# Will this change to a Trainium2 kernel pass its check?

The kernel runs 4 model parts in a row (deberta, vae, musicgen, opt350) on the 8 cores of one Trainium2 chip. It is written with Tile and Bass and kept as a source tree under src/, which a build step joins into one file. The check builds it, runs it in the instruction-level simulator with the race detector on, and compares the outputs with a reference. The source before the change passes.

## The change

~~~diff
--- a/src/common/norm.py
+++ b/src/common/norm.py
@@ -15,13 +15,15 @@
     nc.vector.tensor_scalar(out=out, in0=square, scalar1=1.0 / channels, scalar2=eps, op0=ALU.mult, op1=ALU.add)
     kit.tables.use_ln(nc.scalar.activation(out=out, in_=out, func=ACT.Ln))
     nc.scalar.activation(out=out, in_=out, func=ACT.Exp, scale=-0.5)
-def layer_norm(kit, v, vb, eps, rstd_name, banks):
+def layer_norm(kit, v, vb, eps, rstd_name, banks, work=None):
     nc = kit.nc
     _, kt, n = v.shape
     total = means(kit, vb, banks[0])
     center(kit, v, v, total, slice(0, kt), kt * P)
     nc.scalar.activation(out=vb, in_=v, func=ACT.Square)
     square, rstd = means(kit, vb, banks[1]), kit.new(rstd_name, [n], F32)
+    if work is not None:
+        work(kit)
     inverse_root(kit, rstd[:], square[:], eps, kt * P)
     nc.vector.tensor_tensor(out=v, in0=v, in1=over_tiles(rstd[:], kt), op=ALU.mult)
 def affine(kit, outs, z, params, gain, bias):
--- a/src/deberta/finish.py
+++ b/src/deberta/finish.py
@@ -2,10 +2,10 @@
 from src.common.norm import affine, layer_norm
 from src.common.pe import turn
 from src.deberta import config as c
-def run(kit):
+def run(kit, work):
     nc, par = kit.nc, kit.d_params
     v, vb = kit.kept["d_sum"], kit.kept["d_sumb"]
-    layer_norm(kit, v[:], vb[:], c.EPS, "d_rstd", (0, 1))
+    layer_norm(kit, v[:], vb[:], c.EPS, "d_rstd", (0, 1), work)
     y0T = kit.sb("y0T", [c.KT, c.OWN])
     affine(kit, [y0T], v, par, "g_m", "b_m")
 def by_rows(kit):
--- a/src/musicgen/attend.py
+++ b/src/musicgen/attend.py
@@ -60,21 +60,22 @@
         for m in range(4):
             at = (half + m) * P
             last = chain(nc, acc[:, m, :], [(kit.kept[w][:, r, at : at + P], every[:, r, :]) for r in range(8)])
-            if at == 0:
+            if at == 0 and w == "m_wco":
                 kit.stream.hold(last)
         nc.vector.tensor_tensor(out=x[:, tiles, :], in0=acc[:], in1=x[:, tiles, :], op=ALU.add)
         nc.scalar.copy(xb[:, tiles, :], x[:, tiles, :])
     return x, xb
-def self_attention(kit, *meanwhile):
+def self_attention(kit, work, *meanwhile):
     nc, odd, x, bias = kit.nc, kit.kept["y1odd"], kit.sb("m_x", [c.KT, P], F32), kit.kept["m_bias"]
     cb, sq, rstd = centered(kit, odd, odd)
     qT, kT, v, column = kit.sb("m_qT", [P]), kit.sb("m_kT", [P]), kit.sb("m_v", [P]), kit.sb("m_rcol", [1], F32)
-    q, k = product(kit, "m_wq", cb, 0), product(kit, "m_wk", cb, 1)
+    q, k = product(kit, "m_wq", cb, 5), product(kit, "m_wk", cb, 6)
     spread_root(kit, sq, rstd)
     acc = kit.arena.bank(2, [P + 1], F32, "v")
     chain(nc, acc[:, P : P + 1], [(sq[:, i, :], kit.consts.ones[:, 0:1]) for i in range(4)])
     inverse_root(kit, column[:], acc[:, P : P + 1], c.EPS, 4 * P)
     chain(nc, acc[:, :P], [(cb[:, i % 4, :], kit.kept["m_wv"][:, i, :]) for i in range(c.KT)])
+    work(kit)
     finished(kit, qT, q, rstd, bias[:, 0:1], 0.125)
     finished(kit, kT, k, rstd, bias[:, 1:2], 1.0)
     nc.scalar.activation(out=v[:], in_=acc[:, :P], func=ACT.Copy, scale=column[:])
--- a/src/musicgen/loads.py
+++ b/src/musicgen/loads.py
@@ -15,14 +15,15 @@
         matrix(kit, f"m_w{n}", f"musicgen_w_{n}", c.MT, 128)
     for n in ("q", "k", "v", "cq"):
         matrix(kit, f"m_w{n}", f"musicgen_w_{n}", c.KT, 128)
-    matrix(kit, "m_wo", "musicgen_w_o", c.KT, c.D)
+    matrix(kit, "m_wup", "musicgen_w_up", c.KT, c.HID)
     mask = kit.sb("m_mask", [P], F32)
     kit.nc.gpsimd.memset(mask[:], 0.0)
     kit.nc.gpsimd.affine_select(out=mask[:], in_=mask[:], pattern=[[-1, P]], compare_op=ALU.is_ge, fill=c.MASKED, base=0, channel_multiplier=1)
 def second(kit):
+    matrix(kit, "m_wo", "musicgen_w_o", c.KT, c.D)
+def third(kit):
     matrix(kit, "m_wco", "musicgen_w_co", c.KT, c.D)
-def third(kit):
-    matrix(kit, "m_wup", "musicgen_w_up", c.KT, c.HID)
+def fourth(kit):
     matrix(kit, "m_wdn", "musicgen_w_down", 32, 128)
 def source(kit):
     nc = kit.nc
@@ -37,10 +38,10 @@
     chain(nc, acc[:, 1, :], [(memT[:, k, :], kit.kept["m_wcv"][:, k, :]) for k in range(c.MT)])
     nc.vector.tensor_copy(keys[:], acc[:, 0, :])
     nc.vector.tensor_copy(values[:], acc[:, 1, :])
-def fold(kit):
-    nc, par, bank = kit.nc, kit.m_params, kit.arena.bank
+def biases(kit):
+    nc, par = kit.nc, kit.m_params
     b, bias = kit.sb("m_b16", [3, c.KT]), kit.sb("m_bias", [8], F32)
-    acc = bank(4, [8], F32, "bias")
+    acc = kit.arena.bank(7, [8], F32, "bias")
     for i, n in enumerate(("b_a", "b_c", "b_m")):
         nc.vector.tensor_copy(b[:, i, :], par.cols_of(n))
     for col, (w, at, norm) in enumerate((("q", 0, 0), ("k", 0, 0), ("v", 0, 0), ("cq", 0, 1), *(("up", m * P, 2) for m in range(4)))):
@@ -48,8 +49,9 @@
     nc.vector.tensor_copy(bias[:], acc[:])
     for col in (0, 3):
         nc.vector.tensor_scalar(out=bias[:, col : col + 1], in0=bias[:, col : col + 1], scalar1=0.125, scalar2=None, op0=ALU.mult)
+def gains(kit):
     for w, gain in (("q", "g_a"), ("k", "g_a"), ("v", "g_a"), ("cq", "g_c"), ("up", "g_m")):
         for k in range(c.KT):
             tile = kit.kept[f"m_w{w}"][:, k, :]
-            nc.vector.tensor_scalar(out=tile, in0=tile, scalar1=par.col(gain, k), scalar2=None, op0=ALU.mult)
+            kit.nc.gpsimd.tensor_scalar(out=tile, in0=tile, scalar1=kit.m_params.col(gain, k), scalar2=None, op0=ALU.mult)
 
--- a/src/musicgen/plan.py
+++ b/src/musicgen/plan.py
@@ -6,19 +6,19 @@
     span("m_cols", 4 * 48, "d_tokens", "v_attend"),
     span("m_mask", 512, "d_feed", "m_self"),
     *(span(f"m_w{n}", HEADS, "d_feed", "m_self") for n in "qkv"),
-    span("m_wo", c.KT * ALL, "d_feed", "m_cross"),
+    span("m_wo", c.KT * ALL, "v_conv1", "m_cross"),
     span("m_wcq", HEADS, "d_feed", "m_cross"),
-    span("m_wck", 2 * c.MT * 128, "d_feed", "v_conv2"),
-    span("m_wcv", 2 * c.MT * 128, "d_feed", "v_conv2"),
-    span("m_mem", 2 * c.MEM, "d_feed", "v_conv2"),
-    span("m_memT", 2 * c.MEM, "v_conv2", "v_conv2"),
-    span("m_ckT", 256, "v_conv2", "m_cross"),
-    span("m_cv", 256, "v_conv2", "m_cross"),
-    span("m_wco", c.KT * ALL, "v_conv1", "m_feed"),
-    span("m_wup", 2 * c.KT * c.HID, "v_conv2", "m_feed"),
-    span("m_wdn", 2 * 32 * 128, "v_conv2", "o_merge"),
-    span("m_b16", 64, "v_conv1", "v_attend"),
-    span("m_bias", 32, "v_conv1", "m_feed"),
+    span("m_wck", 2 * c.MT * 128, "d_feed", "m_self"),
+    span("m_wcv", 2 * c.MT * 128, "d_feed", "m_self"),
+    span("m_mem", 2 * c.MEM, "d_feed", "m_self"),
+    span("m_memT", 2 * c.MEM, "m_self", "m_self"),
+    span("m_ckT", 256, "m_self", "m_cross"),
+    span("m_cv", 256, "m_self", "m_cross"),
+    span("m_wco", c.KT * ALL, "v_conv2", "m_feed"),
+    span("m_wup", 2 * c.KT * c.HID, "d_feed", "m_feed"),
+    span("m_wdn", 2 * 32 * 128, "v_attend", "o_merge"),
+    span("m_b16", 64, "d_finish", "v_conv1"),
+    span("m_bias", 32, "d_finish", "m_feed"),
     span("m_x", 2 * ALL, "m_self", "o_merge"),
     span("m_xb", ALL, "m_cross", "m_feed"),
     span("m_c", ALL, "m_self", "m_feed"),
--- a/src/schedule.py
+++ b/src/schedule.py
@@ -38,24 +38,28 @@
     for params in (kit.v_params, kit.m_params, kit.o_params):
         params.turn(7)
 def by_hand(kit):
-    d_finish.run(kit)
-    v_conv.first(kit, v_fold.turn_query_key)
+    d_finish.run(kit, m_loads.biases)
+    v_conv.first(kit, v_fold.wait_1, v_fold.normed_1, v_fold.conv_1)
     m_loads.second(kit)
-    v_conv.second(kit, v_fold.query_key, m_loads.source)
+    v_conv.second(kit, v_fold.wait_2, v_fold.normed_2, v_fold.conv_2)
     m_loads.third(kit)
-    v_mix.run(kit, d_finish.by_rows, v_fold.value_out, m_loads.fold)
+    v_mix.run(kit, v_fold.wait_3, d_finish.by_rows)
     d_finish.send(kit)
     o_loads.first(kit)
+    m_loads.fourth(kit)
     v_attend.run(kit)
-    mixes = m_attend.self_attention(kit, v_finish.run, o_loads.zero_blocks)
+    mixes = m_attend.self_attention(kit, own_output, m_loads.source, o_loads.zero_blocks)
+    mixes = m_attend.cross_attention(kit, mixes, first_cache)
     o_loads.second(kit)
-    mixes = m_attend.cross_attention(kit, mixes, first_cache)
     m_feed.run(kit, mixes, second_cache)
     m_finish.hand_over(kit)
     o_attend.run(kit)
     o_merge.run(kit, m_feed.rest, m_finish.output)
     o_feed.run(kit)
     o_finish.run(kit)
+def own_output(kit):
+    v_attend.own(kit)
+    v_finish.run(kit)
 def first_cache(kit):
     o_loads.turn_cache(kit, 0, 12)
 def second_cache(kit):
@@ -74,6 +78,7 @@
         ):
             step(kit)
         engine = mybir.EngineType
+        m_loads.gains(kit)
         with tc.manual_schedule(engines={engine.PE, engine.DVE, engine.Activation}):
             by_hand(kit)
 
--- a/src/vae/attend.py
+++ b/src/vae/attend.py
@@ -37,7 +37,7 @@
     kit.nc.scalar.copy(pT[:, 4:8, TILES[t]], acc[:, 4:8, :])
 def run(kit):
     nc, bank, vec = kit.nc, kit.arena.bank, kit.kept["v_vec"]
-    hq, x2 = kit.kept["v_hq"], kit.kept["v_x2"]
+    hq = kit.kept["v_hq"]
     qk, row, line = kit.sb("v_qk", [c.CT, Q]), kit.sb("v_row", [Q]), bank(0, [Q], F32, "row")
     chain(nc, line[:1, :], [(kit.kept["v_u"][:, k : k + 1], hq[:, k, :]) for k in range(c.CT)])
     nc.vector.tensor_scalar(out=row[:1, :], in0=line[:1, :], scalar1=vec[:1, 3, 0:1], scalar2=None, op0=ALU.add)
@@ -67,9 +67,13 @@
             at = (2 * half + m) * P
             chain(nc, acc[:, m, :], [(kit.kept["v_hr"][:, t, at : at + P], pT[:, t, :]) for t in range(8)])
         (nc.scalar.copy if half else nc.vector.tensor_copy)(ph[:, 2 * half : 2 * half + 2, :], acc[:])
-    odd, y1T, xb = kit.sb("y1odd", [c.CT, P]), kit.sb("y1T", [c.CT, P]), kit.kept["v_x2all"][:].rearrange("p k r i -> p k (r i)")
     accs = through(kit, kit.kept["v_wvo"], ph, (0, 1))
-    for out, res, cols in ((odd, xb[:, :, c.ODD], TILES[0]), (y1T, x2, TILES[1])):
-        for k in range(c.CT):
-            nc.vector.scalar_tensor_tensor(out=out[:, k, :], in0=accs[k // 2][:, k % 2, cols], scalar=vec[:, 2, k : k + 1], in1=res[:, k, :], op0=ALU.add, op1=ALU.add)
+    residual(kit, kit.sb("y1odd", [c.CT, P]), accs, kit.kept["v_x2all"][:].rearrange("p k r i -> p k (r i)")[:, :, c.ODD], TILES[0])
+    kit.kept["v_accs"] = accs
+def own(kit):
+    residual(kit, kit.sb("y1T", [c.CT, P]), kit.kept["v_accs"], kit.kept["v_x2"], TILES[1])
+def residual(kit, out, accs, res, cols):
+    for k in range(c.CT):
+        kit.nc.vector.scalar_tensor_tensor(out=out[:, k, :], in0=accs[k // 2][:, k % 2, cols], scalar=kit.kept["v_vec"][:, 2, k : k + 1],
+                                           in1=res[:, k, :], op0=ALU.add, op1=ALU.add)
 
--- a/src/vae/conv.py
+++ b/src/vae/conv.py
@@ -1,14 +1,14 @@
 from src.common.kit import ACT, ALU, F32, P
 from src.vae import config as c
 from src.vae.group import scale_shift, silu_wide, statistics
-def spread(kit, x, meanwhile):
+def spread(kit, x, work):
     pay, every = statistics(kit, x), kit.sb("v_all", [8, c.CT, 2], F32)
     kit.exchange.gather(every[: c.GROUPS], pay[: c.GROUPS], "R p c i -> S p R c i")
-    for work in meanwhile:
-        work(kit)
+    work(kit)
     return every
-def convolve(kit, x, w, n, scale, shift, edge):
+def convolve(kit, x, w, n, scale, shift, edge, work):
     accs = [kit.arena.bank(1 + m, [n], F32, "conv") for m in range(c.CT)]
+    work(kit)
     for k in range(c.CT):
         h = silu_wide(kit, x, k, scale, shift, edge)
         for m in range(c.CT):
@@ -16,22 +16,24 @@
                 kit.nc.tensor.matmul(accs[m][:], lhsT=w[:, j, k, m * P : m * P + P], rhs=h[:, j : j + n],
                                      start=k == j == 0, stop=k == c.CT - 1 and j == c.TAPS - 1)
     return accs
-def first(kit, *meanwhile):
+def first(kit, wait, normed, conv):
     nc, par, x = kit.nc, kit.v_params, kit.kept["y0T"][:, 0 : c.CT, :]
     bias = kit.sb("v_b1", [c.CT], F32)
     nc.vector.tensor_tensor(out=bias[:], in0=par.cols_of("b_c1c"), in1=par.cols_of("time"), op=ALU.add)
-    every = spread(kit, x[:, :, c.FIRST], meanwhile)
-    accs = convolve(kit, x[:, :, c.WIDE], kit.kept["v_w1"], 130, *scale_shift(kit, every, "g_r1", "b_r1"), 2)
+    every = spread(kit, x[:, :, c.FIRST], wait)
+    accs = convolve(kit, x[:, :, c.WIDE], kit.kept["v_w1"], 130, *scale_shift(kit, every, "g_r1", "b_r1"), 2, normed)
+    conv(kit)
     y = kit.sb("v_y", [c.CT, 130], F32)
     for m in range(c.CT):
         if m % 2:
             nc.scalar.activation(out=y[:, m, :], in_=accs[m][:], func=ACT.Identity, bias=bias[:, m : m + 1])
         else:
             nc.vector.tensor_scalar(out=y[:, m, :], in0=accs[m][:], scalar1=bias[:, m : m + 1], scalar2=None, op0=ALU.add)
-def second(kit, *meanwhile):
+def second(kit, wait, normed, conv):
     nc, par, y = kit.nc, kit.v_params, kit.kept["v_y"]
-    every = spread(kit, y[:, :, 1:129], meanwhile)
-    accs = convolve(kit, y, kit.kept["v_w2"], P, *scale_shift(kit, every, "g_r2", "b_r2"), 1)
+    every = spread(kit, y[:, :, 1:129], wait)
+    accs = convolve(kit, y, kit.kept["v_w2"], P, *scale_shift(kit, every, "g_r2", "b_r2"), 1, normed)
+    conv(kit)
     x, x2, x2b = kit.kept["y0T"], kit.sb("v_x2", [c.CT, P], F32), kit.sb("v_x2b", [c.CT, P])
     for m in range(c.CT):
         nc.vector.scalar_tensor_tensor(out=x2[:, m, :], in0=accs[m][:], scalar=par.col("b_c2c", m), in1=x[:, m, c.FIRST], op0=ALU.add, op1=ALU.add)
--- a/src/vae/fold.py
+++ b/src/vae/fold.py
@@ -1,45 +1,59 @@
 from src.common.kit import ALU, BF16, F32, P
 from src.common.pe import Evac, chain, turn
 from src.vae import config as c
-BANKS = (5, 6)
-def query_key(kit):
-    evac = Evac(kit, "av")
-    product(kit, kit.sb("v_wqk", [c.CT, c.C]), kit.kept["v_wqT"], kit.kept["v_wkT"], evac)
-    vectors(kit, ((kit.kept["v_wkT"], 0, 0), (kit.kept["v_wqT"], 1, 1)))
-    acc, out = kit.arena.bank(BANKS[1], [1], F32, "bb"), kit.kept["v_vec"]
-    b = kit.kept["v_bias"]
-    chain(kit.nc, acc[:1, :], [(b[:, 0, k : k + 1], b[:, 1, k : k + 1]) for k in range(c.CT)])
-    kit.nc.vector.tensor_copy(out[:1, 3, 0:1], acc[:1, :])
-    kit.nc.vector.tensor_copy(kit.sb("v_u", [c.CT])[:], out[:, 1, :])
-def value_out(kit):
-    turned(kit, "v")
-    product(kit, kit.sb("v_wvo", [c.CT, c.C]), kit.kept["v_wvT"], kit.kept["v_wo"], Evac(kit, "av"))
-    vectors(kit, ((kit.kept["v_wo"], 2, 2),))
-    out = kit.kept["v_vec"]
-    kit.nc.vector.tensor_tensor(out=out[:, 2, :], in0=out[:, 2, :], in1=kit.v_params.cols_of("b_o"), op=ALU.add)
-def turn_query_key(kit):
+BANKS = (5, 6, 7, 5)
+PARTS = {"v_wqk": ("v_wqT", "v_wkT"), "v_wvo": ("v_wvT", "v_wo")}
+def biases(kit):
     b = kit.sb("v_bias", [4, c.CT])
     for i, n in enumerate(("b_q", "b_k", "b_v")):
         kit.nc.vector.tensor_copy(b[:, i, :], kit.v_params.cols_of(n))
-    turned(kit, "q")
-    turned(kit, "k")
-def vectors(kit, which):
-    b, out = kit.kept["v_bias"], kit.sb("v_vec", [4, c.CT], F32)
-    for w, col, to in which:
-        acc = kit.arena.bank(BANKS[0], [c.CT], F32, "vec")
-        for m in range(c.CT):
-            chain(kit.nc, acc[:, m : m + 1], [(w[:, k, m * P : m * P + P], b[:, col, k : k + 1]) for k in range(c.CT)])
-        kit.nc.vector.tensor_copy(out[:, to, :], acc[:])
 def turned(kit, n):
     w, wT, evac = kit.kept[f"v_w{n}"], kit.sb(f"v_w{n}T", [c.CT, c.C]), Evac(kit, "av")
     for o in range(c.CT):
-        acc = kit.arena.bank(BANKS[o % 2], [c.CT, P], BF16, "wT")
+        acc = kit.arena.bank(6 + o % 2, [c.CT, P], BF16, "wT")
         for k in range(c.CT):
             turn(kit, acc[:, k, :], w[:, k, o * P : o * P + P])
         evac.copy(wT[:, o, :], acc[:].rearrange("p k c -> p (k c)"))
-def product(kit, out, aT, b, evac):
-    for m in range(c.CT):
-        acc = kit.arena.bank(BANKS[m % 2], [c.C], F32, "ww")
+def start(kit, name, rows):
+    aT, b = (kit.kept[n] for n in PARTS[name])
+    for m in rows:
+        kit.kept[name, m] = acc = kit.arena.bank(BANKS[m], [c.C], F32, "ww")
         chain(kit.nc, acc[:], [(aT[:, k, m * P : m * P + P], b[:, k, :]) for k in range(c.CT)])
-        evac.copy(out[:, m, :], acc[:])
+def end(kit, name, rows):
+    out = kit.sb(name, [c.CT, c.C])
+    for m in rows:
+        (kit.nc.vector.tensor_copy if m % 2 else kit.nc.scalar.copy)(out[:, m, :], kit.kept[name, m][:])
+def vectors(kit):
+    nc, b, out = kit.nc, kit.kept["v_bias"], kit.sb("v_vec", [4, c.CT], F32)
+    acc = kit.arena.bank(6, [4, c.CT], F32, "vec")
+    for i, (w, col) in enumerate((("v_wkT", 0), ("v_wqT", 1), ("v_wo", 2))):
+        for m in range(c.CT):
+            chain(nc, acc[:, i, m : m + 1], [(kit.kept[w][:, k, m * P : m * P + P], b[:, col, k : k + 1]) for k in range(c.CT)])
+    chain(nc, acc[:1, 3, 0:1], [(b[:, 0, k : k + 1], b[:, 1, k : k + 1]) for k in range(c.CT)])
+    nc.vector.tensor_copy(out[:, 0:3, :], acc[:, 0:3, :])
+    nc.vector.tensor_copy(out[:1, 3, 0:1], acc[:1, 3, 0:1])
+    nc.vector.tensor_tensor(out=out[:, 2, :], in0=out[:, 2, :], in1=kit.v_params.cols_of("b_o"), op=ALU.add)
+    nc.vector.tensor_copy(kit.sb("v_u", [c.CT])[:], out[:, 1, :])
+def wait_1(kit):
+    biases(kit)
+    turned(kit, "q")
+    turned(kit, "k")
+def normed_1(kit):
+    start(kit, "v_wqk", (0, 1))
+def conv_1(kit):
+    start(kit, "v_wqk", (2,))
+def wait_2(kit):
+    end(kit, "v_wqk", (0, 1, 2))
+    start(kit, "v_wqk", (3,))
+    turned(kit, "v")
+    end(kit, "v_wqk", (3,))
+def normed_2(kit):
+    start(kit, "v_wvo", (0, 1))
+def conv_2(kit):
+    start(kit, "v_wvo", (2,))
+def wait_3(kit):
+    end(kit, "v_wvo", (0, 1, 2))
+    start(kit, "v_wvo", (3,))
+    vectors(kit)
+    end(kit, "v_wvo", (3,))
 
--- a/src/vae/plan.py
+++ b/src/vae/plan.py
@@ -11,7 +11,7 @@
     span("v_wqk", W, "v_conv1", "v_attend"),
     span("v_wvo", W, "v_conv1", "v_attend"),
     span("v_bias", 32, "v_conv1", "v_conv2"),
-    span("v_vec", 64, "v_conv1", "v_attend"),
+    span("v_vec", 64, "v_conv1", "m_self"),
     span("v_u", 32, "v_conv1", "v_attend"),
     span("v_stat", 4 * 4 * 6, "v_conv1", "v_mix"),
     span("v_mv", 4 * 4 * 2, "v_conv1", "v_mix"),
@@ -22,7 +22,7 @@
     span("v_total", 32, "v_conv1", "v_mix"),
     span("v_h", 2 * 4 * 132, "v_conv1", "v_conv2"),
     span("v_y", 4 * 4 * 130, "v_conv1", "v_conv2"),
-    span("v_x2", 4 * c.C, "v_conv2", "v_attend"),
+    span("v_x2", 4 * c.C, "v_conv2", "m_self"),
     span("v_x2b", 2 * c.C, "v_conv2", "v_mix"),
     span("v_x2all", 8 * 2 * c.C, "d_feed", "v_attend"),
     span("v_hT", 8 * 2 * c.C, "v_mix", "v_attend"),
@@ -36,7 +36,7 @@
     span("v_p1", 2 * c.N, "v_attend", "v_attend"),
     span("v_pT", 4 * c.N, "v_attend", "v_attend"),
     span("v_ph", 4 * c.C, "v_attend", "v_attend"),
-    span("y1T", 2 * c.C, "v_attend", "m_self"),
+    span("y1T", 2 * c.C, "m_self", "m_self"),
     span("y1odd", 2 * c.C, "v_attend", "m_self"),
     span("y1in", 2 * 7 * c.C, "m_self", "m_cross"),
     span("y1rows", 2 * c.C, "m_self", "m_cross"),
~~~

## Review

In what order do the stages run before the change, and which steps are placed by the scheduler rather than by hand?

~~~text
$ cat -n src/schedule.py | sed -n '1,78p'
1	from contextlib import ExitStack
2	from concourse import mybir
3	from src.common import consts
4	from src.common.arena import Arena
5	from src.common.exchange import Exchange
6	from src.common.kit import Kit
7	from src.common.stream import Stream
8	from src.common.tables import Tables
9	from src.deberta import attend as d_attend
10	from src.deberta import feed as d_feed
11	from src.deberta import finish as d_finish
12	from src.deberta import loads as d_loads
13	from src.deberta import merge as d_merge
14	from src.deberta import plan as d_plan
15	from src.deberta import project as d_project
16	from src.deberta import tokens as d_tokens
17	from src.musicgen import attend as m_attend
18	from src.musicgen import feed as m_feed
19	from src.musicgen import finish as m_finish
20	from src.musicgen import loads as m_loads
21	from src.musicgen import plan as m_plan
22	from src.opt350 import attend as o_attend
23	from src.opt350 import feed as o_feed
24	from src.opt350 import finish as o_finish
25	from src.opt350 import loads as o_loads
26	from src.opt350 import merge as o_merge
27	from src.opt350 import plan as o_plan
28	from src.vae import attend as v_attend
29	from src.vae import conv as v_conv
30	from src.vae import finish as v_finish
31	from src.vae import fold as v_fold
32	from src.vae import loads as v_loads
33	from src.vae import mix as v_mix
34	from src.vae import plan as v_plan
35	def late_consts(kit):
36	    kit.consts.later(kit)
37	def turn_params(kit):
38	    for params in (kit.v_params, kit.m_params, kit.o_params):
39	        params.turn(7)
40	def by_hand(kit):
41	    d_finish.run(kit)
42	    v_conv.first(kit, v_fold.turn_query_key)
43	    m_loads.second(kit)
44	    v_conv.second(kit, v_fold.query_key, m_loads.source)
45	    m_loads.third(kit)
46	    v_mix.run(kit, d_finish.by_rows, v_fold.value_out, m_loads.fold)
47	    d_finish.send(kit)
48	    o_loads.first(kit)
49	    v_attend.run(kit)
50	    mixes = m_attend.self_attention(kit, v_finish.run, o_loads.zero_blocks)
51	    o_loads.second(kit)
52	    mixes = m_attend.cross_attention(kit, mixes, first_cache)
53	    m_feed.run(kit, mixes, second_cache)
54	    m_finish.hand_over(kit)
55	    o_attend.run(kit)
56	    o_merge.run(kit, m_feed.rest, m_finish.output)
57	    o_feed.run(kit)
58	    o_finish.run(kit)
59	def first_cache(kit):
60	    o_loads.turn_cache(kit, 0, 12)
61	def second_cache(kit):
62	    o_loads.turn_cache(kit, 12, 24)
63	def run(tc, ins, outs):
64	    with ExitStack() as stack:
65	        kit = Kit(tc, ins, outs)
66	        kit.arena = Arena(tc, stack, consts.PLAN + d_plan.PLAN + v_plan.PLAN + m_plan.PLAN + o_plan.PLAN)
67	        kit.stream, kit.exchange = Stream(kit), Exchange(kit)
68	        kit.tables = Tables(kit)
69	        kit.tables.ln_exp()
70	        kit.consts = consts.Consts(kit)
71	        for step in (
72	            d_loads.early, d_tokens.run, d_loads.columns, d_loads.late, late_consts, v_loads.params, m_loads.params, o_loads.params,
73	            d_project.run, d_attend.run, d_merge.run, v_loads.weights, m_loads.first, d_feed.run, turn_params,
74	        ):
75	            step(kit)
76	        engine = mybir.EngineType
77	        with tc.manual_schedule(engines={engine.PE, engine.DVE, engine.Activation}):
78	            by_hand(kit)
~~~

The schedule shows m_loads.first before d_feed.run, turn_params next, and by_hand under a manual schedule of PE, DVE and Activation. The MusicGen loads hold matrix, first, source and fold. Which step loads each weight before the change?

~~~text
$ cat -n src/musicgen/loads.py | sed -n '1,54p'
1	from src.common.kit import ALU, BF16, F32, P
2	from src.common.params import Params
3	from src.common.pe import chain, turn
4	from src.musicgen import config as c
5	def params(kit):
6	    rows = [(n, [(0, kit.ins[f"musicgen_{n}"])], 8) for n in ("g_a", "b_a", "g_c", "b_c", "g_m", "b_m")]
7	    kit.m_params = Params(kit, "m", rows, kit.nc.gpsimd)
8	def matrix(kit, tile, name, kt, n):
9	    w = kit.sb(tile, [kt, n])
10	    kit.stream.load(w, (w[:], kit.ins[name].rearrange("(k p) n -> p k n", p=P)))
11	def first(kit):
12	    mem = kit.sb("m_mem", [c.MEM])
13	    kit.stream.load(mem, (mem[:], kit.ins["musicgen_mem"][:, :]))
14	    for n in ("ck", "cv"):
15	        matrix(kit, f"m_w{n}", f"musicgen_w_{n}", c.MT, 128)
16	    for n in ("q", "k", "v", "cq"):
17	        matrix(kit, f"m_w{n}", f"musicgen_w_{n}", c.KT, 128)
18	    matrix(kit, "m_wo", "musicgen_w_o", c.KT, c.D)
19	    mask = kit.sb("m_mask", [P], F32)
20	    kit.nc.gpsimd.memset(mask[:], 0.0)
21	    kit.nc.gpsimd.affine_select(out=mask[:], in_=mask[:], pattern=[[-1, P]], compare_op=ALU.is_ge, fill=c.MASKED, base=0, channel_multiplier=1)
22	def second(kit):
23	    matrix(kit, "m_wco", "musicgen_w_co", c.KT, c.D)
24	def third(kit):
25	    matrix(kit, "m_wup", "musicgen_w_up", c.KT, c.HID)
26	    matrix(kit, "m_wdn", "musicgen_w_down", 32, 128)
27	def source(kit):
28	    nc = kit.nc
29	    mem, memT = kit.kept["m_mem"], kit.sb("m_memT", [c.MT, P])
30	    acc = kit.arena.bank(6, [c.MT, P], BF16, "memT")
31	    for k in range(c.MT):
32	        turn(kit, acc[:, k, :], mem[:, k * P : k * P + P])
33	    nc.scalar.copy(memT[:], acc[:])
34	    keys, values = kit.sb("m_ckT", [P]), kit.sb("m_cv", [P])
35	    acc = kit.arena.bank(7, [2, P], F32, "src")
36	    chain(nc, acc[:, 0, :], [(kit.kept["m_wck"][:, k, :], memT[:, k, :]) for k in range(c.MT)])
37	    chain(nc, acc[:, 1, :], [(memT[:, k, :], kit.kept["m_wcv"][:, k, :]) for k in range(c.MT)])
38	    nc.vector.tensor_copy(keys[:], acc[:, 0, :])
39	    nc.vector.tensor_copy(values[:], acc[:, 1, :])
40	def fold(kit):
41	    nc, par, bank = kit.nc, kit.m_params, kit.arena.bank
42	    b, bias = kit.sb("m_b16", [3, c.KT]), kit.sb("m_bias", [8], F32)
43	    acc = bank(4, [8], F32, "bias")
44	    for i, n in enumerate(("b_a", "b_c", "b_m")):
45	        nc.vector.tensor_copy(b[:, i, :], par.cols_of(n))
46	    for col, (w, at, norm) in enumerate((("q", 0, 0), ("k", 0, 0), ("v", 0, 0), ("cq", 0, 1), *(("up", m * P, 2) for m in range(4)))):
47	        chain(nc, acc[:, col : col + 1], [(kit.kept[f"m_w{w}"][:, k, at : at + P], b[:, norm, k : k + 1]) for k in range(c.KT)])
48	    nc.vector.tensor_copy(bias[:], acc[:])
49	    for col in (0, 3):
50	        nc.vector.tensor_scalar(out=bias[:, col : col + 1], in0=bias[:, col : col + 1], scalar1=0.125, scalar2=None, op0=ALU.mult)
51	    for w, gain in (("q", "g_a"), ("k", "g_a"), ("v", "g_a"), ("cq", "g_c"), ("up", "g_m")):
52	        for k in range(c.KT):
53	            tile = kit.kept[f"m_w{w}"][:, k, :]
54	            nc.vector.tensor_scalar(out=tile, in0=tile, scalar1=par.col(gain, k), scalar2=None, op0=ALU.mult)
~~~

Beside the loads, the MusicGen attention holds the calls that now run between own_output, source and zero_blocks. Which banks and tiles does each part use?

~~~text
$ cat -n src/musicgen/attend.py | sed -n '1,80p'
1	from src.common.kit import ACT, ALU, AxisX, BF16, F32, P
2	from src.common.norm import center, inverse_root, means
3	from src.common.pe import chain, turn
4	from src.musicgen import config as c
5	HEADS = (slice(0, 64), slice(64, 128))
6	def centered(kit, x, xb):
7	    kt = xb.shape[1]
8	    cb, sq, rstd = kit.new("m_c", [kt, P]), kit.new("m_sq", [kt, P]), kit.new("m_rstd", [P], F32)
9	    total, half = means(kit, xb, 3), kt // 2
10	    for tiles in (slice(0, half), slice(half, kt)):
11	        center(kit, cb, x, total, tiles, kt * P)
12	        kit.nc.scalar.activation(out=sq[:, tiles, :], in_=cb[:, tiles, :], func=ACT.Square)
13	    return cb, sq, rstd
14	def spread_root(kit, sq, rstd):
15	    square = means(kit, sq, 3)
16	    inverse_root(kit, rstd[:], square[:], c.EPS, sq.shape[1] * P)
17	def product(kit, w, cb, bank):
18	    acc, kt = kit.arena.bank(bank, [P], F32, "wc"), cb.shape[1]
19	    chain(kit.nc, acc[:], [(kit.kept[w][:, k, :], cb[:, k % kt, :]) for k in range(c.KT)])
20	    return acc
21	def finished(kit, out, acc, rstd, bias, scale):
22	    kit.nc.vector.scalar_tensor_tensor(out=out[:], in0=acc[:], scalar=scale, in1=rstd[:], op0=ALU.mult, op1=ALU.mult)
23	    kit.nc.vector.tensor_scalar(out=out[:], in0=out[:], scalar1=bias, scalar2=None, op0=ALU.add)
24	def heads(kit, qT, kT, v, mask, bias, *meanwhile):
25	    nc, bank = kit.nc, kit.arena.bank
26	    s, p, pT = kit.new("m_s", [2, P], F32), kit.new("m_p", [2, P]), kit.new("m_pT", [2, P])
27	    small, mix, every = kit.new("m_small", [2, 4], F32), kit.new("m_mix", [P]), kit.new("m_all", [8, P])
28	    score = [bank(b, [P], F32, "score") for b in (1, 2)]
29	    for i, rows in enumerate(HEADS):
30	        nc.tensor.matmul(score[i][:], lhsT=qT[rows, :], rhs=kT[rows, :], start=True, stop=True)
31	    for i in (0, 1):
32	        top = small[:, i, 0:1]
33	        if mask is not None:
34	            nc.vector.tensor_tensor_reduce(out=s[:, i, :], in0=score[i][:], in1=mask[:], scale=-1.0, scalar=3.0e38, op0=ALU.add, op1=ALU.min, accum_out=top)
35	            nc.scalar.activation(out=p[:, i, :], in_=s[:, i, :], func=ACT.Exp, scale=-1.0, bias=top, accum_out=small[:, i, 1:2])
36	        else:
37	            nc.vector.tensor_reduce(out=top, in_=score[i][:], axis=AxisX, op=ALU.max, negate=True)
38	            nc.scalar.activation(out=p[:, i, :], in_=score[i][:], func=ACT.Exp, bias=top, accum_out=small[:, i, 1:2])
39	    turned, out = bank(0, [2, P], BF16, "pT"), bank(4, [P], F32, "mix")
40	    for i in (0, 1):
41	        total = small[:, i, 1:2]
42	        nc.vector.reciprocal(total, total)
43	        nc.vector.tensor_scalar(out=p[:, i, :], in0=p[:, i, :], scalar1=total, scalar2=None, op0=ALU.mult)
44	        turn(kit, turned[:, i, :], p[:, i, :])
45	    nc.vector.tensor_copy(pT[:], turned[:])
46	    for i, rows in enumerate(HEADS):
47	        nc.tensor.matmul(out[rows, :], lhsT=v[:, rows], rhs=pT[:, i, :], start=True, stop=True)
48	    if bias is None:
49	        nc.scalar.copy(mix[:], out[:])
50	    else:
51	        nc.scalar.activation(out=mix[:], in_=out[:], func=ACT.Identity, bias=bias)
52	    kit.exchange.gather(every[:], mix[:], "R p i -> S p R i")
53	    for work in meanwhile:
54	        work(kit)
55	    return every
56	def project(kit, every, w):
57	    nc, x, xb = kit.nc, kit.kept["m_x"], kit.new("m_xb", [c.KT, P])
58	    for half in (0, 4):
59	        acc, tiles = kit.arena.bank(1 + half // 4, [4, P], F32, "o"), slice(half, half + 4)
60	        for m in range(4):
61	            at = (half + m) * P
62	            last = chain(nc, acc[:, m, :], [(kit.kept[w][:, r, at : at + P], every[:, r, :]) for r in range(8)])
63	            if at == 0:
64	                kit.stream.hold(last)
65	        nc.vector.tensor_tensor(out=x[:, tiles, :], in0=acc[:], in1=x[:, tiles, :], op=ALU.add)
66	        nc.scalar.copy(xb[:, tiles, :], x[:, tiles, :])
67	    return x, xb
68	def self_attention(kit, *meanwhile):
69	    nc, odd, x, bias = kit.nc, kit.kept["y1odd"], kit.sb("m_x", [c.KT, P], F32), kit.kept["m_bias"]
70	    cb, sq, rstd = centered(kit, odd, odd)
71	    qT, kT, v, column = kit.sb("m_qT", [P]), kit.sb("m_kT", [P]), kit.sb("m_v", [P]), kit.sb("m_rcol", [1], F32)
72	    q, k = product(kit, "m_wq", cb, 0), product(kit, "m_wk", cb, 1)
73	    spread_root(kit, sq, rstd)
74	    acc = kit.arena.bank(2, [P + 1], F32, "v")
75	    chain(nc, acc[:, P : P + 1], [(sq[:, i, :], kit.consts.ones[:, 0:1]) for i in range(4)])
76	    inverse_root(kit, column[:], acc[:, P : P + 1], c.EPS, 4 * P)
77	    chain(nc, acc[:, :P], [(cb[:, i % 4, :], kit.kept["m_wv"][:, i, :]) for i in range(c.KT)])
78	    finished(kit, qT, q, rstd, bias[:, 0:1], 0.125)
79	    finished(kit, kT, k, rstd, bias[:, 1:2], 1.0)
80	    nc.scalar.activation(out=v[:], in_=acc[:, :P], func=ACT.Copy, scale=column[:])
~~~

Beside the MusicGen attention, the VAE attention leaves accs alive over the stage border in the changed kernel. Which banks does through take?

~~~text
$ cat -n src/vae/attend.py | sed -n '1,74p'
1	from src.common.kit import ACT, ALU, AxisX, BF16, F32, P
2	from src.common.pe import chain, turn
3	from src.vae import config as c
4	from src.vae.mix import by_rows
5	Q = 2 * P
6	TILES = (slice(0, P), slice(P, Q))
7	def through(kit, w, x, banks):
8	    out = []
9	    for half, b in enumerate(banks):
10	        acc = kit.arena.bank(b, [2, Q], F32, "wx")
11	        for m in range(2):
12	            at = (2 * half + m) * P
13	            chain(kit.nc, acc[:, m, :], [(w[:, k, at : at + P], x[:, k, :]) for k in range(c.CT)])
14	        out.append(acc)
15	    return out
16	def scores(kit, t, qk, row, b):
17	    score, hT, ones = kit.arena.bank(b, [c.N], F32, "score"), kit.kept["v_hT"], kit.consts.ones
18	    for at in (0, 512):
19	        pairs = [(qk[:, k, TILES[t]], hT[:, k, at : at + 512]) for k in range(c.CT)]
20	        chain(kit.nc, score[:, at : at + 512], pairs + [(row[:1, TILES[t]], ones[:1, 0:1].to_broadcast([1, 512]))])
21	    return score
22	def softmax(kit, t, score):
23	    nc, small, p = kit.nc, kit.sb(f"v_small{t}", [2], F32), kit.sb(f"v_p{t}", [c.N])
24	    top, total = small[:, 0:1], small[:, 1:2]
25	    nc.vector.tensor_reduce(out=top, in_=score[:], axis=AxisX, op=ALU.max)
26	    nc.vector.tensor_scalar(out=top, in0=top, scalar1=-c.SCALE, scalar2=None, op0=ALU.mult)
27	    nc.scalar.activation(out=p[:], in_=score[:], func=ACT.Exp, scale=c.SCALE, bias=top, accum_out=total)
28	    return p, total
29	def scaled(kit, p, total):
30	    kit.nc.vector.reciprocal(total, total)
31	    kit.nc.vector.tensor_scalar(out=p[:], in0=p[:], scalar1=total, scalar2=None, op0=ALU.mult)
32	def turned(kit, t, p, pT, b):
33	    acc = kit.arena.bank(b, [8, P], BF16, "pT")
34	    for i in range(8):
35	        turn(kit, acc[:, i, :], p[:, i * P : i * P + P])
36	    kit.nc.vector.tensor_copy(pT[:, 0:4, TILES[t]], acc[:, 0:4, :])
37	    kit.nc.scalar.copy(pT[:, 4:8, TILES[t]], acc[:, 4:8, :])
38	def run(kit):
39	    nc, bank, vec = kit.nc, kit.arena.bank, kit.kept["v_vec"]
40	    hq, x2 = kit.kept["v_hq"], kit.kept["v_x2"]
41	    qk, row, line = kit.sb("v_qk", [c.CT, Q]), kit.sb("v_row", [Q]), bank(0, [Q], F32, "row")
42	    chain(nc, line[:1, :], [(kit.kept["v_u"][:, k : k + 1], hq[:, k, :]) for k in range(c.CT)])
43	    nc.vector.tensor_scalar(out=row[:1, :], in0=line[:1, :], scalar1=vec[:1, 3, 0:1], scalar2=None, op0=ALU.add)
44	    for half, acc in enumerate(through(kit, kit.kept["v_wqk"], hq, (1, 2))):
45	        for m in range(2):
46	            k = 2 * half + m
47	            if m:
48	                nc.scalar.activation(out=qk[:, k, :], in_=acc[:, m, :], func=ACT.Identity, bias=vec[:, 0, k : k + 1])
49	            else:
50	                nc.vector.tensor_scalar(out=qk[:, k, :], in0=acc[:, m, :], scalar1=vec[:, 0, k : k + 1], scalar2=None, op0=ALU.add)
51	    by_rows(kit, (0, 1))
52	    pT, score = kit.sb("v_pT", [8, Q]), [scores(kit, 0, qk, row, 3)]
53	    p = [softmax(kit, 0, score[0])]
54	    score.append(scores(kit, 1, qk, row, 0))
55	    by_rows(kit, (2, 3))
56	    scaled(kit, *p[0])
57	    p.append(softmax(kit, 1, score[1]))
58	    turned(kit, 0, p[0][0], pT, 5)
59	    by_rows(kit, (4, 5))
60	    scaled(kit, *p[1])
61	    by_rows(kit, (6, 7))
62	    turned(kit, 1, p[1][0], pT, 2)
63	    ph = kit.sb("v_ph", [c.CT, Q])
64	    for half, b in enumerate((3, 4)):
65	        acc = bank(b, [2, Q], F32, "ph")
66	        for m in range(2):
67	            at = (2 * half + m) * P
68	            chain(nc, acc[:, m, :], [(kit.kept["v_hr"][:, t, at : at + P], pT[:, t, :]) for t in range(8)])
69	        (nc.scalar.copy if half else nc.vector.tensor_copy)(ph[:, 2 * half : 2 * half + 2, :], acc[:])
70	    odd, y1T, xb = kit.sb("y1odd", [c.CT, P]), kit.sb("y1T", [c.CT, P]), kit.kept["v_x2all"][:].rearrange("p k r i -> p k (r i)")
71	    accs = through(kit, kit.kept["v_wvo"], ph, (0, 1))
72	    for out, res, cols in ((odd, xb[:, :, c.ODD], TILES[0]), (y1T, x2, TILES[1])):
73	        for k in range(c.CT):
74	            nc.vector.scalar_tensor_tensor(out=out[:, k, :], in0=accs[k // 2][:, k % 2, cols], scalar=vec[:, 2, k : k + 1], in1=res[:, k, :], op0=ALU.add, op1=ALU.add)
~~~

Lines 47 and 54 of src/musicgen/loads.py place fold's bias chain ahead of its gain scaling, while the change calls gains ahead of by_hand and biases inside it; banks 0 and 1 must hold accs until own. Hazards: scaled weights under biases, arena overflow, a bank reused too early, and a blocked sync queue. Which row does Params.col read, and is any gain folded into b?

~~~text
$ cat -n src/common/params.py | sed -n '1,25p'
1	from src.common.kit import BF16, F32, P
2	class Params:
3	    def __init__(self, kit, layer, rows, queue):
4	        self.kit, self.layer, self.at, self.total = kit, layer, {}, sum(n for _, _, n in rows)
5	        assert self.total <= P
6	        self.stack, at = kit.sb(f"{layer}_rows", [P]), 0
7	        for name, parts, n in rows:
8	            for col, src in parts:
9	                width = src.shape[-1] if n == 1 else P
10	                queue.dma_start(out=self.stack[at : at + n, col : col + width], in_=src.rearrange("(r c) -> r c", c=width))
11	            self.at[name] = (at, n)
12	            at += n
13	    def turn(self, bank):
14	        nc, n = self.kit.nc, self.total
15	        flat = self.kit.arena.bank(bank, [P], BF16, "params")
16	        nc.tensor.transpose(flat[:, :n], self.stack[:n, :], self.kit.consts.ident[:n, :n])
17	        self.cols = self.kit.sb(f"{self.layer}_cols", [n], F32)
18	        nc.vector.tensor_copy(self.cols[:], flat[:, :n])
19	    def col(self, name, i=0, rows=slice(0, P)):
20	        at, n = self.at[name]
21	        assert i < n
22	        return self.cols[rows, at + i : at + i + 1]
23	    def cols_of(self, name):
24	        at, n = self.at[name]
25	        return self.cols[:, at : at + n]
~~~

If every MusicGen gain were one in the tested inputs, gains before biases would change nothing; the JAX reference decides what the MusicGen gains and biases are. How does reference.py set g_a, b_a, g_c, b_c, g_m and b_m?

~~~text
$ cat -n reference.py | sed -n '1,80p'
1	"""4 layers in a row; each one after the first takes a block of the output before it, and every output is returned.
2	1. One DeBERTa-style relative bias, base layer on 1280 positions.
3	2. SD-VAE-style 1-D residual block and attention on 1024 positions.
4	3. One MusicGen-small decoder layer on 128 positions, attending to 128 source positions.
5	4. One OPT-350M layer, one new token for each of 24 sequences with a cache of 128.
6	"""
7	import jax
8	import jax.numpy as jnp
9	
10	kernel_name = "stack_deberta_vae_musicgen_opt350"
11	
12	
13	def _draw(key, shape, scale, shift):
14	    return (shift + scale * jax.random.normal(key, shape, jnp.float32)).astype(jnp.bfloat16)
15	
16	
17	def setup_inputs():
18	    ks = jax.random.split(jax.random.key(0), 79)
19	    return {
20	        "deberta_x": _draw(ks[0], (1280, 768), 1.0, 0.0),
21	        "deberta_w_q": _draw(ks[1], (768, 768), 0.04691, 0.0),
22	        "deberta_b_q": _draw(ks[2], (768,), 0.1, 0.0),
23	        "deberta_w_k": _draw(ks[3], (768, 768), 0.04691, 0.0),
24	        "deberta_b_k": _draw(ks[4], (768,), 0.1, 0.0),
25	        "deberta_w_v": _draw(ks[5], (768, 768), 0.036084, 0.0),
26	        "deberta_b_v": _draw(ks[6], (768,), 0.1, 0.0),
27	        "deberta_pos_bias": _draw(ks[7], (12, 2559), 1.0, 0.0),
28	        "deberta_w_o": _draw(ks[8], (768, 768), 0.072169, 0.0),
29	        "deberta_b_o": _draw(ks[9], (768,), 0.1, 0.0),
30	        "deberta_g_a": _draw(ks[10], (768,), 0.1, 1.0),
31	        "deberta_b_a": _draw(ks[11], (768,), 0.1, 0.0),
32	        "deberta_w_up": _draw(ks[12], (768, 3072), 0.036084, 0.0),
33	        "deberta_b_up": _draw(ks[13], (3072,), 0.1, 0.0),
34	        "deberta_w_down": _draw(ks[14], (3072, 768), 0.018042, 0.0),
35	        "deberta_b_down": _draw(ks[15], (768,), 0.1, 0.0),
36	        "deberta_g_m": _draw(ks[16], (768,), 0.1, 1.0),
37	        "deberta_b_m": _draw(ks[17], (768,), 0.1, 0.0),
38	        "vae_g_r1": _draw(ks[20], (512,), 0.1, 1.0),
39	        "vae_b_r1": _draw(ks[21], (512,), 0.1, 0.0),
40	        "vae_w_c1": _draw(ks[22], (3, 512, 512), 0.036084, 0.0),
41	        "vae_b_c1c": _draw(ks[23], (512,), 0.1, 0.0),
42	        "vae_time": _draw(ks[24], (1, 512), 0.5, 0.0),
43	        "vae_g_r2": _draw(ks[25], (512,), 0.1, 1.0),
44	        "vae_b_r2": _draw(ks[26], (512,), 0.1, 0.0),
45	        "vae_w_c2": _draw(ks[27], (3, 512, 512), 0.036084, 0.0),
46	        "vae_b_c2c": _draw(ks[28], (512,), 0.1, 0.0),
47	        "vae_g_at": _draw(ks[29], (512,), 0.1, 1.0),
48	        "vae_b_at": _draw(ks[30], (512,), 0.1, 0.0),
49	        "vae_w_q": _draw(ks[31], (512, 512), 0.057452, 0.0),
50	        "vae_b_q": _draw(ks[32], (512,), 0.1, 0.0),
51	        "vae_w_k": _draw(ks[33], (512, 512), 0.057452, 0.0),
52	        "vae_b_k": _draw(ks[34], (512,), 0.1, 0.0),
53	        "vae_w_v": _draw(ks[35], (512, 512), 0.044194, 0.0),
54	        "vae_b_v": _draw(ks[36], (512,), 0.1, 0.0),
55	        "vae_w_o": _draw(ks[37], (512, 512), 0.088388, 0.0),
56	        "vae_b_o": _draw(ks[38], (512,), 0.1, 0.0),
57	        "musicgen_mem": _draw(ks[41], (128, 768), 1.0, 0.0),
58	        "musicgen_g_a": _draw(ks[42], (1024,), 0.1, 1.0),
59	        "musicgen_b_a": _draw(ks[43], (1024,), 0.1, 0.0),
60	        "musicgen_w_q": _draw(ks[44], (1024, 1024), 0.040625, 0.0),
61	        "musicgen_w_k": _draw(ks[45], (1024, 1024), 0.040625, 0.0),
62	        "musicgen_w_v": _draw(ks[46], (1024, 1024), 0.03125, 0.0),
63	        "musicgen_w_o": _draw(ks[47], (1024, 1024), 0.0625, 0.0),
64	        "musicgen_g_c": _draw(ks[48], (1024,), 0.1, 1.0),
65	        "musicgen_b_c": _draw(ks[49], (1024,), 0.1, 0.0),
66	        "musicgen_w_cq": _draw(ks[50], (1024, 1024), 0.040625, 0.0),
67	        "musicgen_w_ck": _draw(ks[51], (768, 1024), 0.04691, 0.0),
68	        "musicgen_w_cv": _draw(ks[52], (768, 1024), 0.036084, 0.0),
69	        "musicgen_w_co": _draw(ks[53], (1024, 1024), 0.0625, 0.0),
70	        "musicgen_g_m": _draw(ks[54], (1024,), 0.1, 1.0),
71	        "musicgen_b_m": _draw(ks[55], (1024,), 0.1, 0.0),
72	        "musicgen_w_up": _draw(ks[56], (1024, 4096), 0.03125, 0.0),
73	        "musicgen_w_down": _draw(ks[57], (4096, 1024), 0.015625, 0.0),
74	        "opt350_w_q": _draw(ks[60], (1024, 1024), 0.040625, 0.0),
75	        "opt350_b_q": _draw(ks[61], (1024,), 0.1, 0.0),
76	        "opt350_w_k": _draw(ks[62], (1024, 1024), 0.040625, 0.0),
77	        "opt350_b_k": _draw(ks[63], (1024,), 0.1, 0.0),
78	        "opt350_w_v": _draw(ks[64], (1024, 1024), 0.03125, 0.0),
79	        "opt350_b_v": _draw(ks[65], (1024,), 0.1, 0.0),
80	        "opt350_k_past": _draw(ks[66], (24, 16, 128, 64), 1.3, 0.0),
~~~

Lines 58-59, 64 and 70-71 of reference.py draw gains as 1 plus 0.1 times a normal and biases as 0.1 times a normal, so scaled weights give other biases. The rest of reference.py shows the MusicGen norm. How do g and b enter?

~~~text
$ cat -n reference.py | sed -n '120,199p'
120	    c = c - jnp.mean(c, axis=(0, 2), keepdims=True)
121	    h = (c * jax.lax.rsqrt(jnp.mean(c * c, axis=(0, 2), keepdims=True) + 1e-06)).reshape(1024, 512) * g_r1 + b_r1
122	    wide = jnp.pad(jax.nn.silu(h), ((1, 1), (0, 0)))
123	    y = sum(wide[j:j + 1024, :] @ w_c1[j] for j in range(3)) + b_c1c
124	    y = y + time
125	    c = y.reshape(1024, 32, 16)
126	    c = c - jnp.mean(c, axis=(0, 2), keepdims=True)
127	    h = (c * jax.lax.rsqrt(jnp.mean(c * c, axis=(0, 2), keepdims=True) + 1e-06)).reshape(1024, 512) * g_r2 + b_r2
128	    wide = jnp.pad(jax.nn.silu(h), ((1, 1), (0, 0)))
129	    y = sum(wide[j:j + 1024, :] @ w_c2[j] for j in range(3)) + b_c2c
130	    x = x + y
131	    c = x.reshape(1024, 32, 16)
132	    c = c - jnp.mean(c, axis=(0, 2), keepdims=True)
133	    h = (c * jax.lax.rsqrt(jnp.mean(c * c, axis=(0, 2), keepdims=True) + 1e-06)).reshape(1024, 512) * g_at + b_at
134	    q = (h @ w_q + b_q).reshape(1024, 1, 1, 512)
135	    k = (h @ w_k + b_k).reshape(1024, 1, 512)
136	    val = (h @ w_v + b_v).reshape(1024, 1, 512)
137	    s = jnp.einsum("tkge,rke->kgtr", q, k) * 0.044194174
138	    mix = jnp.einsum("kgtr,rke->tkge", jax.nn.softmax(s, axis=-1), val).reshape(1024, 512)
139	    y = mix @ w_o + b_o
140	    x = x + y
141	    return x.astype(jnp.bfloat16)
142	
143	
144	def _musicgen(x, mem, g_a, b_a, w_q, w_k, w_v, w_o, g_c, b_c, w_cq, w_ck, w_cv, w_co, g_m, b_m, w_up, w_down):
145	    x, mem, g_a, b_a, w_q, w_k, w_v, w_o, g_c, b_c, w_cq, w_ck, w_cv, w_co, g_m, b_m, w_up, w_down = (a.astype(jnp.float32) for a in (x, mem, g_a, b_a, w_q, w_k, w_v, w_o, g_c, b_c, w_cq, w_ck, w_cv, w_co, g_m, b_m, w_up, w_down))
146	    h = _ln(x, g_a, b_a, 1e-05)
147	    q = (h @ w_q).reshape(128, 16, 1, 64)
148	    k = (h @ w_k).reshape(128, 16, 64)
149	    val = (h @ w_v).reshape(128, 16, 64)
150	    s = jnp.einsum("tkge,rke->kgtr", q, k) * 0.125
151	    gap = jnp.arange(128)[:, None] - jnp.arange(128)[None, :]
152	    s = jnp.where((gap >= 0), s, -jnp.inf)
153	    mix = jnp.einsum("kgtr,rke->tkge", jax.nn.softmax(s, axis=-1), val).reshape(128, 1024)
154	    y = mix @ w_o
155	    x = x + y
156	    h = _ln(x, g_c, b_c, 1e-05)
157	    q = (h @ w_cq).reshape(128, 16, 1, 64)
158	    k = (mem @ w_ck).reshape(128, 16, 64)
159	    val = (mem @ w_cv).reshape(128, 16, 64)
160	    s = jnp.einsum("tkge,rke->kgtr", q, k) * 0.125
161	    mix = jnp.einsum("kgtr,rke->tkge", jax.nn.softmax(s, axis=-1), val).reshape(128, 1024)
162	    y = mix @ w_co
163	    x = x + y
164	    h = _ln(x, g_m, b_m, 1e-05)
165	    pre = h @ w_up
166	    hid = jax.nn.gelu(pre, approximate=True)
167	    y = hid @ w_down
168	    x = x + y
169	    return x.astype(jnp.bfloat16)
170	
171	
172	def _opt350(x, w_q, b_q, w_k, b_k, w_v, b_v, k_past, v_past, w_o, b_o, g_a, b_a, w_up, b_up, w_down, b_down, g_m, b_m):
173	    x, w_q, b_q, w_k, b_k, w_v, b_v, k_past, v_past, w_o, b_o, g_a, b_a, w_up, b_up, w_down, b_down, g_m, b_m = (a.astype(jnp.float32) for a in (x, w_q, b_q, w_k, b_k, w_v, b_v, k_past, v_past, w_o, b_o, g_a, b_a, w_up, b_up, w_down, b_down, g_m, b_m))
174	    q = (x @ w_q + b_q).reshape(24, 16, 1, 64)
175	    k = (x @ w_k + b_k).reshape(24, 16, 64)
176	    val = (x @ w_v + b_v).reshape(24, 16, 64)
177	    keys = jnp.concatenate([k_past, k[:, :, None, :]], axis=2)
178	    vals = jnp.concatenate([v_past, val[:, :, None, :]], axis=2)
179	    s = jnp.einsum("bkge,bkse->bkgs", q, keys) * 0.125
180	    mix = jnp.einsum("bkgs,bkse->bkge", jax.nn.softmax(s, axis=-1), vals).reshape(24, 1024)
181	    y = mix @ w_o + b_o
182	    x = _ln(x + y, g_a, b_a, 1e-05)
183	    pre = x @ w_up + b_up
184	    hid = jnp.maximum(pre, 0.0)
185	    y = hid @ w_down + b_down
186	    x = _ln(x + y, g_m, b_m, 1e-05)
187	    return x.astype(jnp.bfloat16)
188	
189	
190	def reference(deberta_x, deberta_w_q, deberta_b_q, deberta_w_k, deberta_b_k, deberta_w_v, deberta_b_v, deberta_pos_bias, deberta_w_o, deberta_b_o, deberta_g_a, deberta_b_a, deberta_w_up, deberta_b_up, deberta_w_down, deberta_b_down, deberta_g_m, deberta_b_m, vae_g_r1, vae_b_r1, vae_w_c1, vae_b_c1c, vae_time, vae_g_r2, vae_b_r2, vae_w_c2, vae_b_c2c, vae_g_at, vae_b_at, vae_w_q, vae_b_q, vae_w_k, vae_b_k, vae_w_v, vae_b_v, vae_w_o, vae_b_o, musicgen_mem, musicgen_g_a, musicgen_b_a, musicgen_w_q, musicgen_w_k, musicgen_w_v, musicgen_w_o, musicgen_g_c, musicgen_b_c, musicgen_w_cq, musicgen_w_ck, musicgen_w_cv, musicgen_w_co, musicgen_g_m, musicgen_b_m, musicgen_w_up, musicgen_w_down, opt350_w_q, opt350_b_q, opt350_w_k, opt350_b_k, opt350_w_v, opt350_b_v, opt350_k_past, opt350_v_past, opt350_w_o, opt350_b_o, opt350_g_a, opt350_b_a, opt350_w_up, opt350_b_up, opt350_w_down, opt350_b_down, o
191	    y0 = _deberta(deberta_x, deberta_w_q, deberta_b_q, deberta_w_k, deberta_b_k, deberta_w_v, deberta_b_v, deberta_pos_bias, deberta_w_o, deberta_b_o, deberta_g_a, deberta_b_a, deberta_w_up, deberta_b_up, deberta_w_down, deberta_b_down, deberta_g_m, deberta_b_m)
192	    y1 = _vae(y0[256:, :512], vae_g_r1, vae_b_r1, vae_w_c1, vae_b_c1c, vae_time, vae_g_r2, vae_b_r2, vae_w_c2, vae_b_c2c, vae_g_at, vae_b_at, vae_w_q, vae_b_q, vae_w_k, vae_b_k, vae_w_v, vae_b_v, vae_w_o, vae_b_o)
193	    y2 = _musicgen(jnp.concatenate([y1[1:256:2, :], y1[1:256:2, :512]], axis=1), musicgen_mem, musicgen_g_a, musicgen_b_a, musicgen_w_q, musicgen_w_k, musicgen_w_v, musicgen_w_o, musicgen_g_c, musicgen_b_c, musicgen_w_cq, musicgen_w_ck, musicgen_w_cv, musicgen_w_co, musicgen_g_m, musicgen_b_m, musicgen_w_up, musicgen_w_down)
194	    y3 = _opt350(y2[104:, :1024], opt350_w_q, opt350_b_q, opt350_w_k, opt350_b_k, opt350_w_v, opt350_b_v, opt350_k_past, opt350_v_past, opt350_w_o, opt350_b_o, opt350_g_a, opt350_b_a, opt350_w_up, opt350_b_up, opt350_w_down, opt350_b_down, opt350_g_m, opt350_b_m)
195	    return y0, y1, y2, y3
~~~

The folds now leave banks 5, 6 and 7 unread across statistics. Which banks do the group statistics and scale_shift take?

~~~text
$ cat -n src/vae/group.py | sed -n '1,45p'
1	from src.common.consts import rsqrt
2	from src.common.kit import ACT, ALU, AxisX, F32
3	from src.vae import config as c
4	def statistics(kit, x):
5	    nc = kit.nc
6	    st, mv, pay = kit.sb("v_stat", [c.CT, 6], F32), kit.sb("v_mv", [c.CT, 2], F32), kit.sb("v_pay", [c.CT, 2], F32)
7	    for k in range(c.CT):
8	        nc.vector.bn_stats(out=st[:, k, :], in_=x[:, k, :])
9	        nc.vector.bn_aggr(out=mv[:, k, :], in_=st[:, k, :])
10	    sq = kit.sb("v_norm", [8, c.CT], F32)
11	    nc.vector.tensor_tensor(out=sq[:, 0, :], in0=mv[:, :, 0], in1=mv[:, :, 0], op=ALU.mult)
12	    nc.vector.tensor_tensor(out=mv[:, :, 1], in0=sq[:, 0, :], in1=mv[:, :, 1], op=ALU.add)
13	    acc = kit.arena.bank(0, [c.CT, 2], F32, "gsum")
14	    nc.tensor.matmul(acc[: c.GROUPS], lhsT=kit.consts.to_group[:, : c.GROUPS], rhs=mv[:], start=True, stop=True)
15	    nc.vector.tensor_copy(pay[: c.GROUPS], acc[: c.GROUPS])
16	    return pay
17	def scale_shift(kit, every, gain, bias, by_ln=False):
18	    nc, par = kit.nc, kit.v_params
19	    acc, ms = kit.arena.bank(0, [8, 2 * c.CT], F32, "gn"), kit.sb("v_total", [c.CT, 2], F32)
20	    last = nc.tensor.matmul(acc[:], lhsT=kit.consts.from_group[: c.GROUPS, :], rhs=every[: c.GROUPS].rearrange("p r c i -> p r (c i)"), start=True, stop=True)
21	    kit.stream.hold(last)
22	    flat = ms[:].rearrange("p c i -> p (c i)")
23	    nc.vector.tensor_reduce(out=flat, in_=acc[:].rearrange("p r c -> p c r"), axis=AxisX, op=ALU.add)
24	    nc.vector.tensor_scalar(out=flat, in0=flat, scalar1=1.0 / c.SHARE, scalar2=None, op0=ALU.mult)
25	    t = kit.sb("v_norm", [8, c.CT], F32)
26	    sq, var, scale, shift = (t[:, i, :] for i in range(4))
27	    mean = ms[:, :, 0]
28	    nc.vector.tensor_tensor(out=sq, in0=mean, in1=mean, op=ALU.mult)
29	    nc.vector.scalar_tensor_tensor(out=var, in0=ms[:, :, 1], scalar=c.EPS, in1=sq, op0=ALU.add, op1=ALU.subtract)
30	    if by_ln:
31	        kit.tables.use_ln(nc.scalar.activation(out=var, in_=var, func=ACT.Ln))
32	        nc.scalar.activation(out=var, in_=var, func=ACT.Exp, scale=-0.5)
33	    else:
34	        rsqrt(kit, var, var)
35	    nc.vector.tensor_tensor(out=scale, in0=var, in1=par.cols_of(gain), op=ALU.mult)
36	    nc.vector.tensor_tensor(out=sq, in0=mean, in1=scale, op=ALU.mult)
37	    nc.vector.tensor_tensor(out=shift, in0=par.cols_of(bias), in1=sq, op=ALU.subtract)
38	    return scale, shift
39	def silu_wide(kit, x, k, scale, shift, edge):
40	    nc, n = kit.nc, x.shape[-1]
41	    h = kit.sb("v_h", [c.CT, 132])[:, k, :n]
42	    nc.scalar.activation(out=h, in_=x[:, k, :], func=ACT.Silu, scale=scale[:, k : k + 1], bias=shift[:, k : k + 1])
43	    for cols, flag in ((h[:, 0:edge], "low"), (h[:, n - edge : n], "high")):
44	        nc.vector.tensor_scalar(out=cols, in0=cols, scalar1=kit.consts.inner[flag], scalar2=None, op0=ALU.mult)
45	    return h
~~~

Group code takes bank 0 alone in lines 13 and 19; that keeps banks 5 to 7 for the folds in those lines. The size of the bias fault against the tolerance is open. Which library lines set a tolerance?

~~~text
$ grep -rnE 'rtol|atol|vtol|resid_var|assert_close|allclose' lib/concourse
(library or docs, not printed)
~~~

The grep pointed to lib/concourse/test_utils.py lines 54 to 88 for the comparison. What default limits does assert_close take?

~~~text
$ cat -n lib/concourse/test_utils.py | sed -n '18,92p'
(library or docs, not printed)
~~~

Lines 22 to 89 of test_utils.py show a default residual-variance limit of 1e-4, then an elementwise fallback of 1e-6; whether the check keeps these defaults was not shown. Which docs lines say whether a read traced after a write in another engine follows that write?

~~~text
$ grep -rnE 'traced order|trace order|manual_schedule\(|earlier in the trace|traced earlier|written earlier' docs
(library or docs, not printed)
~~~

Beside the ordering search, the folds now index kit.kept by a pair and call kit.sb after their parts, and biases reads kit.kept for m_wup. What do kept, sb and new do in src/common/kit.py?

~~~text
$ cat -n src/common/kit.py | sed -n '1,29p'
1	from concourse import bass, mybir
2	BF16, F32 = mybir.dt.bfloat16, mybir.dt.float32
3	ACT = mybir.ActivationFunctionType
4	ALU = mybir.AluOpType
5	P = 128
6	CORES = 8
7	GROUPS = [list(range(CORES))]
8	ds = bass.ds
9	AxisX = mybir.AxisListType.X
10	class Place:
11	    def __init__(self, nc):
12	        self.engines, self.held = {"sp": nc.sync, "pool": nc.gpsimd, "dve": nc.vector}, {}
13	    def load(self, engine):
14	        if engine not in self.held:
15	            self.held[engine] = self.engines[engine].partition_id()
16	        return self.held[engine]
17	class Kit:
18	    def __init__(self, tc, ins, outs):
19	        self.tc, self.nc, self.ins, self.outs = tc, tc.nc, ins, outs
20	        self.pid = Place(tc.nc)
21	        self.arena = self.stream = self.exchange = self.consts = self.tables = None
22	        self.kept = {}
23	    def sb(self, name, shape, dtype=BF16):
24	        if name not in self.kept:
25	            self.kept[name] = self.arena.sbuf(name, shape, dtype)
26	        return self.kept[name]
27	    def new(self, name, shape, dtype=BF16):
28	        self.kept[name] = self.arena.sbuf(name, shape, dtype)
29	        return self.kept[name]
~~~

The docs lines say that inside a manual_schedule region each listed engine issues in written order, while Tile still puts in the waits for the data; sb keeps one tile per name. The shown lines give no tolerance for the check itself. Do the outputs still match the reference?

## Verdict

1. The change splits fold. Before, src/musicgen/loads.py line 47 multiplied b by the raw weights on the PE, and line 54 scaled those weights afterwards.
2. Now run emits gains before manual_schedule and by_hand, and biases runs inside d_finish.run. Both use the same kept tiles, so Tile's data waits order the scaling first.
3. The reference (lines 146 to 165) gives (xhat * g + b) @ W, so the bias must be b @ W. The kernel now forms b @ (g * W). Params.cols_of returns plain b, and reference.py lines 58, 64 and 70 draw g around 1 with scale 0.1, so the fault is not zero. It reaches q, k, v, cq and up, hence y2 and likely y3.
4. The default residual-variance limit is 1e-4; the fault is likely near or above it. The limit of the check was not seen, so this stays the main doubt.
5. PSUM: statistics and scale_shift use bank 0 (group.py lines 13, 19), convolve banks 1 to 4, folds 5 to 7. Accs in banks 0 and 1 survive self_attention up to own, which uses 2, 3, 5 and 6.
6. Open: full arena placement was not worked through; overflow is unlikely, since m_wo leaves d_feed where m_wup enters. Blocking of the sync queue or gpsimd was not closed; a deadlock or race there looks less likely.

Forecast: wrong values.

## The check

~~~text
tile_stack_deberta_vae_musicgen_opt350.py: 46 modules, 1609 lines
Relative error of output 0 in the simulator: 2.747e-03
Relative error of output 1 in the simulator: 3.805e-03
Relative error of output 2 in the simulator: 1.098e-02
Relative error of output 3 in the simulator: 2.172e-02
E   AssertionError: relative error 2.172133e-02 > 2e-2 in output 3
E   assert 0.021721333295454243 < 0.02
1 failed
~~~

## Finding the cause

The run answered the open question: output 3 has a relative error of 2.172e-02 against the limit 2e-2, and output 2 has 1.098e-02, while no race or deadlock is reported. This patch moves gains behind d_finish.run, where biases reads the raw weights. Do the errors of outputs 2 and 3 fall below the limit?

The message names output 3, whose relative error of 2.172e-02 exceeds 2e-2. The change called m_loads.gains in run of src/schedule.py ahead of the manual_schedule region, while biases runs later, inside d_finish.run. Gains rewrites m_wq, m_wk, m_wv, m_wcq and m_wup in place, and biases then reads those same kept tiles, so Tile's data waits make the read follow the scaling. The bias columns become b @ (g * W), whereas reference.py lines 146, 156 and 164 need b @ W beside xhat @ (g * W). The old fold chained the biases first (line 47) and scaled afterwards (line 54). The small bias fault enters y2, which feeds the OPT layer and so output 3.

~~~diff
--- a/src/schedule.py
+++ b/src/schedule.py
@@ -39,6 +39,7 @@
         params.turn(7)
 def by_hand(kit):
     d_finish.run(kit, m_loads.biases)
+    m_loads.gains(kit)
     v_conv.first(kit, v_fold.wait_1, v_fold.normed_1, v_fold.conv_1)
     m_loads.second(kit)
     v_conv.second(kit, v_fold.wait_2, v_fold.normed_2, v_fold.conv_2)
@@ -78,7 +79,6 @@
         ):
             step(kit)
         engine = mybir.EngineType
-        m_loads.gains(kit)
         with tc.manual_schedule(engines={engine.PE, engine.DVE, engine.Activation}):
             by_hand(kit)
 
~~~

The kernel likely builds and passes: the scaling on gpsimd now waits for the bias chains and comes ahead of the products in self_attention. Outputs 0 and 1 should keep errors near 2.7e-03 and 3.8e-03, and outputs 2 and 3 should fall clearly below their present errors.

~~~text
tile_stack_deberta_vae_musicgen_opt350.py: 46 modules, 1609 lines
Relative error of output 0 in the simulator: 2.747e-03
Relative error of output 1 in the simulator: 3.805e-03
Relative error of output 2 in the simulator: 5.024e-03
Relative error of output 3 in the simulator: 9.510e-03
1 passed
~~~

The fix was run again with one part left out at a time (lines of the changed kernel):
- src/schedule.py:42: needed; without it: E   AssertionError: relative error 8.466621e-02 > 2e-2 in output 2
- src/schedule.py:81: needed; without it: E   AssertionError: relative error 9.225750e-02 > 2e-2 in output 2

## Why

In src/schedule.py the change called m_loads.gains ahead of by_hand, while m_loads.biases ran later, inside d_finish.run. Gains scales m_wq, m_wk, m_wv, m_wcq and m_wup in place, so the chains in biases gave b @ (g * W), where the old fold had formed b @ W before its scaling. Output 3 came out at 2.172e-02 against the limit 2e-2. With gains moved directly behind d_finish.run, outputs 2 and 3 fell to 5.024e-03 and 9.510e-03, and the check passed. The runs do not isolate the share of each matrix.

In these runs, scaling the weights in place before the bias chains missed the limit, while chaining the biases from the raw weights and scaling once afterwards, as the old fold and the repaired version do, held.

Read before the verdict: src/schedule.py:1-78, src/musicgen/loads.py:1-54, src/musicgen/attend.py:1-80, src/vae/attend.py:1-74, src/common/params.py:1-25, reference.py:1-80, reference.py:120-199, src/vae/group.py:1-45, lib/concourse/test_utils.py:18-92, src/common/kit.py:1-29.
